# Will this change to a Trainium2 kernel pass its check?

The kernel runs 3 model parts in a row (internlm, longf, tinymoe) on the 8 cores of one Trainium2 chip. It is written with Tile and Bass and kept as a source tree under src/, which a build step joins into one file. The check builds it, runs it in the instruction-level simulator with the race detector on, and compares the outputs with a reference. The source before the change passes.

## The change

~~~diff
--- a/src/common/warm.py
+++ b/src/common/warm.py
@@ -1,3 +1,8 @@
+def start_pe(k, count, bank):
+    k.nc.tensor.wait_ge(k.s.con, 1)
+    rows = k.t.ones.unsqueeze(1).to_broadcast([128, 4, 128])
+    for _ in range(count):
+        k.nc.tensor.matmul(k.bank[bank], k.t.ones, rows, start=True, stop=True)
 def pe(k, count, bank):
     rows = k.t.ident.unsqueeze(1).to_broadcast([128, 4, 128])
     for _ in range(count):
--- a/src/longf/config.py
+++ b/src/longf/config.py
@@ -10,8 +10,9 @@
 SCALE = 0.125
 LOCAL_TILE = ({1: 0, 2: 1}, {4: 0, 3: 1})
 LOCAL_TOKEN = (0, 64, 128, 192, 128, 192, 0, 64)
-LOAD_QKV, LOAD_BO, LOAD_VEC, LOAD_BUP, LOAD_BDOWN = (BEFORE + n for n in (2, 3, 11, 12, 13))
-LOADS = 14
-BIASES = 5
+LOAD_QKV, LOAD_BO, LOAD_VEC, LOAD_BUP, LOAD_BDOWN = (BEFORE + n for n in (2, 6, 14, 15, 16))
+LOAD_BIASES = range(BEFORE + 3, BEFORE + 6)
+LOADS = 17
+B_V, B_Q, B_K = 0, 192, 384
 BIG_O, BIG_UP, BIG_DOWN = 4, 8, 10
 
--- a/src/longf/plan.py
+++ b/src/longf/plan.py
@@ -3,7 +3,7 @@
 from src.common.routes import EIGHT, SIXTEEN
 from src.common.types import BF, F32
 from src.internlm.config import LOADS as BEFORE
-from src.longf.config import BIG_DOWN, BIG_O, BIG_UP, HALF, HEADS, LOAD_QKV
+from src.longf.config import B_K, B_Q, B_V, BIG_DOWN, BIG_O, BIG_UP, HALF, HEADS, LOAD_BO
 PLACES = {
     "q": (R2, (128, 2, 256), BF), "kk": (R2 + 1024, (128, 2, 384), BF), "vv": (R2 + 2560, (128, 3, 192), BF),
     "lx": (R2 + 3712, (128, 2, 2, 3, 128), BF), "lown": (R2 + 8320, (128, 2, 3, 64), BF), "lmix": (R2 + 9088, (64, 3, 256), BF),
@@ -11,27 +11,19 @@
     "x1b": (R2 + 14464, (128, 384), BF), "x1T": (R2 + 15232, (128, 3, 2, 64), BF), "xg": (R2 + 16000, (128, 4, 3, 2, 64), BF), "hid": (R2 + 19072, (128, 6, 256), BF),
     "part2": (R2 + 22144, (128, 2, 768), BF), "got2": (R2 + 28288, (128, 4, 384), BF), "sum2": (R2 + 31360, (128, 2, 384), F32),
     "y1b": (R2 + 34432, (128, 384), BF), "rows": (R2 + 35200, (128, 1536), BF), "vec": (R2 + 38272, (128, 4, 384), BF),
-    "bqk": (R2 + 41344, (128, 4), BF), "bqf": (R2 + 41376, (128, 4), F32), "bn": (R2 + 41408, (128, 6), F32), "mv": (R2 + 41440, (128, 2), F32),
+    "bn": (R2 + 41408, (128, 6), F32), "mv": (R2 + 41440, (128, 2), F32),
     "ln": (R2 + 41472, (128, 8), F32),
     "wq2": (C, (128, 6, 192), BF), "wk2": (C + 2304, (128, 6, 192), BF), "wv2": (C + 4608, (128, 6, 192), BF), "wo2": (C + 6912, (128, 6, 768), BF),
     "wu": (C + 16128, (128, 6, 768), BF), "wd": (C + 25344, (128, 6, 768), BF), "y1": (R2 + 22144, (128, 8, 384), BF),
 }
-LOCAL = "bl bb lk lq ld la lo st pr rs ct xb xf xt xv up ge dn dc dd zz yb".split()
+LOCAL = "lk lq ld la lo st pr rs ct xb xf xt xv up ge dn dc dd zz yb".split()
 REMOTE = ["x2r0", "x2r1", "x2o", "x2h", "x3r", "x4r", "x4b", "y1c", "y1r"]
 SENT = ["x2s", "x2hs", "x3s", "x4s", "x4bs", "y1cs", "y1s"]
 def load_heads(k):
     by_chunk = lambda n: k.ins["longf_" + n].rearrange("(h p c) n -> p h c n", h=2, c=3)
     loads = [(dst.rearrange("p (h c) n -> p h c n", h=2), by_chunk(n)) for dst, n in ((k.t.wq2, "w_q"), (k.t.wk2, "w_k"), (k.t.wv2, "w_v"))]
+    loads += [(k.t.rows[64:65, at : at + 192], k.ins["longf_" + n][:].unsqueeze(0)) for at, n in ((B_V, "b_v"), (B_Q, "b_q"), (B_K, "b_k"))]
     stream.small(k.nc, k.ring, BEFORE, loads)
-def load_biases(k):
-    t, get = k.t, lambda n: k.ins["longf_" + n]
-    loads = [
-        (t.bqk[:, 0:1], get("b_q")[0:128].unsqueeze(1)), (t.bqk[:, 1:2], get("b_k")[0:128].unsqueeze(1)),
-        (t.bqk[0:64, 2:3], get("b_q")[128:192].unsqueeze(1)), (t.bqk[64:128, 2:3], get("b_k")[128:192].unsqueeze(1)),
-        (t.rows[64:65, 0:192], get("b_v")[:].unsqueeze(0)),
-    ]
-    for dst, src in loads:
-        k.nc.scalar.dma_start(dst, src).then_inc(k.s.bl, 16)
 def load_small(k):
     t, ins = k.t, k.ins
     row = lambda n, lo, hi: ins["longf_" + n][lo:hi].unsqueeze(0)
@@ -39,7 +31,7 @@
     for j, n in enumerate(("g_a", "b_a", "g_m", "b_m")):
         loads += [(t.vec[64 * h : 64 * h + 64, j], row(n, HALF * h, HALF * h + HALF).to_broadcast([64, HALF])) for h in range(2)]
     loads += [(t.rows[0:1, 0:768], row("b_up", 0, 768)), (t.rows[32:33, 0:768], row("b_down", 0, 768))]
-    stream.small(k.nc, k.ring, LOAD_QKV + 1, loads)
+    stream.small(k.nc, k.ring, LOAD_BO, loads)
 def load_big(k, j, dst, name, credits):
     src = k.ins["longf_" + name].rearrange("(c p) n -> p c n", p=128)
     stream.large(k.nc, k.big, j, [([(dst[:, c : c + 2], src[:, c : c + 2]) for c in (0, 2, 4)], credits)])
--- a/src/longf/project.py
+++ b/src/longf/project.py
@@ -2,47 +2,40 @@
 from src.common.routes import SIXTEEN
 from src.common.stream import RING
 from src.common.types import ACT, ALU
-from src.longf.config import BIASES, CHUNKS, LOAD_QKV, OWNERS, SCALE
+from src.longf.config import B_K, B_Q, B_V, CHUNKS, LOAD_BIASES, LOAD_QKV, OWNERS, SCALE
 ORDER = (1, 0)
 KBANK, QBANK = (2, 5), (3, 6)
-def bias_dve(k):
-    dve, t = k.nc.vector, k.t
-    dve.wait_ge(k.s.bl, 16 * BIASES)
-    dve.tensor_copy(t.bqf[:, 1:3], t.bqk[:, 1:3])
-    dve.tensor_scalar(t.bqf[:, 0:1], t.bqk[:, 0:1], SCALE, None, ALU.mult).then_inc(k.s.bb, 1)
 def pe(k, n):
     pe, t, s, l = k.nc.tensor, k.t, k.s, ORDER[n]
     if n == 0:
-        for j in range(LOAD_QKV - 2, LOAD_QKV + 1):
+        for j in (*range(LOAD_QKV - 2, LOAD_QKV + 1), *LOAD_BIASES):
             pe.wait_ge(k.ring[j % RING], 16 * (j // RING + 1))
-        pe.wait_ge(s.bl, 16 * BIASES)
         pe.wait_ge(s.ex, 10)
+    ones, row = t.ones[64:65, :], lambda at, lo, hi: t.rows[64:65, at + lo : at + hi]
+    kacc, qacc = k.bank[KBANK[n]], k.bank[QBANK[n]]
+    biases = [(kacc[:, 0:128], row(B_K, 0, 128), ones), (kacc[0:64, 128:256], row(B_Q, 128, 192), ones), (kacc[64:128, 128:256], row(B_K, 128, 192), ones),
+              (qacc[:, 0:128], row(B_Q, 0, 128), ones), (qacc[:, 128:320], ones, row(B_V, 0, 192))]
+    for out, left, right in biases:
+        pe.matmul(out, left, right, start=True, stop=False, skip_group_check=True)
     pe.wait_ge(getattr(s, f"x2r{l}"), SIXTEEN * OWNERS)
     x = [t.lx[:, l, c // 3, c % 3] for c in range(CHUNKS)]
-    acc = k.bank[KBANK[n]]
-    accumulate(pe, acc[:, 0:128], ((t.wk2[:, c, 0:128], x[c]) for c in range(CHUNKS)))
+    accumulate(pe, kacc[:, 0:128], ((t.wk2[:, c, 0:128], x[c]) for c in range(CHUNKS)), new=False)
     for c in range(CHUNKS):
-        pe.matmul(acc[0:64, 128:256], t.wq2[:, c, 128:192], x[c], start=c == 0, stop=c == CHUNKS - 1, skip_group_check=True)
-        last = pe.matmul(acc[64:128, 128:256], t.wk2[:, c, 128:192], x[c], start=c == 0, stop=c == CHUNKS - 1, skip_group_check=True)
+        pe.matmul(kacc[0:64, 128:256], t.wq2[:, c, 128:192], x[c], start=False, stop=c == CHUNKS - 1, skip_group_check=True)
+        last = pe.matmul(kacc[64:128, 128:256], t.wk2[:, c, 128:192], x[c], start=False, stop=c == CHUNKS - 1, skip_group_check=True)
     last.then_inc(s.lk, 1)
-    acc = k.bank[QBANK[n]]
-    accumulate(pe, acc[:, 0:128], ((t.wq2[:, c, 0:128], x[c]) for c in range(CHUNKS)))
-    bias = (t.ones[64:65, :], t.rows[64:65, 0:192])
-    accumulate(pe, acc[:, 128:320], [bias, *((x[c], t.wv2[:, c]) for c in range(CHUNKS))]).then_inc(s.lq, 1)
+    accumulate(pe, qacc[:, 0:128], ((t.wq2[:, c, 0:128], x[c]) for c in range(CHUNKS)), new=False)
+    accumulate(pe, qacc[:, 128:320], ((x[c], t.wv2[:, c]) for c in range(CHUNKS)), new=False).then_inc(s.lq, 1)
 def dve(k, n):
     dve, t, l, acc = k.nc.vector, k.t, ORDER[n], k.bank[KBANK[n]]
     here = slice(128 * l, 128 * l + 128)
-    if n == 0:
-        dve.wait_ge(k.s.bb, 1)
     dve.wait_ge(k.s.lk, n + 1)
-    dve.tensor_scalar(t.kk[:, 0, here], acc[:, 0:128], t.bqf[:, 1:2], None, ALU.add)
-    dve.tensor_scalar(t.q[0:64, 1, here], acc[0:64, 128:256], t.bqf[0:64, 2:3], SCALE, ALU.add, ALU.mult)
-    dve.tensor_scalar(t.kk[0:64, 1, here], acc[64:128, 128:256], t.bqf[64:128, 2:3], None, ALU.add).then_inc(k.s.ld, 1)
+    dve.tensor_copy(t.kk[:, 0, here], acc[:, 0:128])
+    dve.tensor_copy(t.kk[0:64, 1, here], acc[64:128, 128:256])
+    dve.tensor_scalar(t.q[0:64, 1, here], acc[0:64, 128:256], SCALE, None, ALU.mult).then_inc(k.s.ld, 1)
 def act(k, n):
     a, t, l, acc = k.nc.scalar, k.t, ORDER[n], k.bank[QBANK[n]]
-    if n == 0:
-        a.wait_ge(k.s.bb, 1)
     a.wait_ge(k.s.lq, n + 1)
-    a.activation(t.q[:, 0, 128 * l : 128 * l + 128], acc[:, 0:128], ACT.Identity, bias=t.bqf[:, 0:1], scale=SCALE)
+    a.activation(t.q[:, 0, 128 * l : 128 * l + 128], acc[:, 0:128], ACT.Copy, scale=SCALE)
     a.copy(t.vv[:, l], acc[:, 128:320]).then_inc(k.s.la, 1)
 
--- a/src/order/attention.py
+++ b/src/order/attention.py
@@ -13,6 +13,7 @@
     mplan.load_pieces(k, 0, 1)
     k.here = k.nc.sync.partition_id() == 0
 def pe(k):
+    warm.start_pe(k, 8, 6)
     for i in range(2):
         turn.pe(k, i)
         project.pe(k, i, 0, 16, ("wk", "wv"))
@@ -59,7 +60,6 @@
     for b in range(3):
         output.block_pe(k, 0, b)
 def act(k):
-    lplan.load_biases(k)
     k.nc.scalar.preload_act_table_set("natural_log_exp_and_others")
     norm.act(k, 0)
     norm.act(k, 1)
--- a/src/order/longf.py
+++ b/src/order/longf.py
@@ -30,7 +30,6 @@
     for step, u in zip("xxtxttxxtxtt", (10, 11, 10, 12, 11, 12, 13, 14, 13, 15, 14, 15)):
         (attend.exp_act if step == "x" else attend.turned_act)(k, u)
 def dve(k):
-    project.bias_dve(k)
     for n in range(2):
         project.dve(k, n)
     steps = {"m": attend.max_dve, "w": attend.weigh_dve, "o": attend.mixed_dve}
~~~

## Review

The change moves the longf q, k and v biases from the scalar queue into the shared load ring and seeds PSUM groups with them. Which lines of src/ name the load counts, the ring, the rows tile and the ones tile?

~~~text
$ grep -rnE 'LOADS|LOAD_|RING|BEFORE|t\.rows|t\.ones|"ones"|"rows"|s\.con\b|s\.ex\b|BIASES' src
src/tinymoe/gates.py:1:from src.common.stream import RING
src/tinymoe/gates.py:4:from src.tinymoe.config import EXPERTS, LOAD_GATES, TOKENS
src/tinymoe/gates.py:7:    dve.wait_ge(k.ring[LOAD_GATES % RING], 16 * (LOAD_GATES // RING + 1))
src/tinymoe/gates.py:18:    pe.matmul(k.bank[7][:, 0 : EXPERTS * TOKENS], t.ones[0:TOKENS, :], t.diag.rearrange("t e u -> t (e u)"), start=True, stop=True).then_inc(s.gq, 1)
src/tinymoe/config.py:1:from src.internlm.config import LOADS as FIRST
src/tinymoe/config.py:2:from src.longf.config import LOADS as BEFORE
src/tinymoe/config.py:10:LOAD_GATES, LOAD_GAIN = FIRST + BEFORE, FIRST + BEFORE + 1
src/tinymoe/plan.py:7:from src.tinymoe.config import BIG_PIECES, CHUNKS, LOAD_GATES, PIECES, WIDTH
src/tinymoe/plan.py:36:    stream.small(k.nc, k.ring, LOAD_GATES, [(k.t.gt, k.ins["tinymoe_gates"][:]), (k.t.gm, k.ins["tinymoe_g_m"].rearrange("(p c) -> p c", c=CHUNKS))])
src/tinymoe/enter.py:5:from src.common.stream import RING
src/tinymoe/enter.py:7:from src.tinymoe.config import CHUNKS, HALF, LOAD_GAIN, ROWS, SOURCES
src/tinymoe/enter.py:49:    pe.wait_ge(s.con, REP)
src/tinymoe/enter.py:57:    dve.wait_ge(k.ring[LOAD_GAIN % RING], 16 * (LOAD_GAIN // RING + 1))
src/internlm/turn.py:1:from src.common.stream import RING
src/internlm/turn.py:3:from src.internlm.config import CHUNKS, LOAD_GAIN, LOAD_X
src/internlm/turn.py:5:    pe, t, j = k.nc.tensor, k.t, LOAD_X[i]
src/internlm/turn.py:8:    pe.wait_ge(k.ring[j % RING], 16 * (j // RING + 1))
src/internlm/turn.py:19:        dve.wait_ge(k.ring[LOAD_GAIN % RING], 16 * (LOAD_GAIN // RING + 1))
src/internlm/norm.py:3:from src.common.stream import RING
src/internlm/norm.py:5:from src.internlm.config import LOAD_X, WIDTH
src/internlm/norm.py:7:    a, t, sq, j = k.nc.scalar, k.t, k.s.sq, LOAD_X[i]
src/internlm/norm.py:9:        a.wait_ge(k.s.con, EPS)
src/internlm/norm.py:10:    a.wait_ge(k.ring[j % RING], 16 * (j // RING + 1))
src/internlm/config.py:12:LOAD_X = (0, 6, 9, 12, 13)
src/internlm/config.py:13:LOAD_GAIN = 1
src/internlm/config.py:14:LOAD_W = {"wk": (2, 4), "wv": (3, 5), "wq": (7, 8)}
src/internlm/config.py:15:LOAD_SIN = 11
src/internlm/config.py:16:LOAD_XO = 17
src/internlm/config.py:17:LOADS = 18
src/internlm/output.py:3:from src.common.stream import BIG, PARTS, RING
src/internlm/output.py:4:from src.internlm.config import BIG_O, CHUNKS, FIRST, GROUP, LOAD_XO, OWN, STEPS, UNITS, block
src/internlm/output.py:11:        for j in range(LOAD_XO - 3, LOAD_XO + 1):
src/internlm/output.py:12:            pe.wait_ge(k.ring[j % RING], 16 * (j // RING + 1))
src/internlm/output.py:15:        pe.wait_ge(s.ex, UNITS - 1)
src/internlm/output.py:17:        pe.wait_ge(s.ex, UNITS + 6)
src/internlm/project.py:1:from src.common.stream import RING
src/internlm/project.py:3:from src.internlm.config import CHUNKS, LOAD_SIN, LOAD_W
src/internlm/project.py:15:                j = LOAD_W[w][c // 8]
src/internlm/project.py:16:                pe.wait_ge(k.ring[j % RING], 16 * (j // RING + 1))
src/internlm/project.py:25:        for j in (LOAD_SIN - 1, LOAD_SIN):
(98 lines in all)
~~~

The listing gave 40 of 98 lines: tinymoe/config.py derives LOAD_GATES from the longf LOADS, and internlm/config.py line 17 has LOADS = 18; the longf and common files were cut off. Which lines below src/longf use rows, the load names, bqf, bqk, the biases or accumulate?

~~~text
$ grep -rnE 'LOAD|RING|BEFORE|rows|ones|BIAS|bqf|bqk|s\.b[lb]\b|bias|def accumulate|accumulate\(|bank\[' src/longf
src/longf/parts.py:18:            rows = slice(64 * (peer % 2), 64 * (peer % 2) + 64)
src/longf/parts.py:20:                send(g, to_near(arm, peer), t.got2[64 * h : 64 * h + 64, me % MATES], t.part2[rows, tile, HALF * h : HALF * h + HALF], s.x4b, s.x4bs)
src/longf/config.py:1:from src.internlm.config import LOADS as BEFORE
src/longf/config.py:13:LOAD_QKV, LOAD_BO, LOAD_VEC, LOAD_BUP, LOAD_BDOWN = (BEFORE + n for n in (2, 3, 11, 12, 13))
src/longf/config.py:14:LOADS = 14
src/longf/config.py:15:BIASES = 5
src/longf/output.py:4:from src.common.stream import BIG, PARTS, RING
src/longf/output.py:5:from src.longf.config import BIG_O, CHUNKS, FIRST_UNIT, HALF, HEADS, LOAD_BO, LOAD_VEC, OWNERS, UNITS
src/longf/output.py:8:    pe.wait_ge(k.ring[LOAD_BO % RING], 16 * (LOAD_BO // RING + 1))
src/longf/output.py:13:    y = [k.bank[0][64 * h : 64 * h + 64, 0:HALF] for h in range(2)]
src/longf/output.py:15:        pe.matmul(y[h], t.ones[0:1, 0:64], t.rows[0:1, 768 + HALF * h : 768 + HALF * h + HALF], start=True, stop=False, skip_group_check=True)
src/longf/output.py:27:    dve, t, s, y = k.nc.vector, k.t, k.s, k.bank[0][:, 0:HALF]
src/longf/output.py:28:    for j in range(LOAD_VEC - 7, LOAD_VEC + 1):
src/longf/output.py:29:        dve.wait_ge(k.ring[j % RING], 16 * (j // RING + 1))
src/longf/mlp.py:4:from src.common.stream import BIG, PARTS, RING
src/longf/mlp.py:6:from src.longf.config import BIG_DOWN, BIG_UP, CHUNKS, FIRST_UNIT, HALF, HIDDEN, LOAD_BDOWN, LOAD_BUP, MATES, UNITS
src/longf/mlp.py:26:    pe, t, s, acc = k.nc.tensor, k.t, k.s, k.bank[ROWS[q]]
src/longf/mlp.py:28:        pe.wait_ge(k.ring[LOAD_BUP % RING], 16 * (LOAD_BUP // RING + 1))
src/longf/mlp.py:33:        ones = t.ones[0:1, :].unsqueeze(1).to_broadcast([1, 2, 128])
src/longf/mlp.py:34:        pe.matmul(acc[:, 256 * f : 256 * f + 256], t.rows[0:1, lo : lo + 128], ones, start=f == 0, stop=False, skip_group_check=True)
src/longf/mlp.py:40:        last = accumulate(pe, acc[:, 256 * f : 256 * f + 256], pairs, new=False)
src/longf/mlp.py:44:    k.nc.scalar.activation(k.t.hid[:, 2 * q : 2 * q + 2].rearrange("p f t -> p (f t)"), k.bank[ROWS[q]], ACT.Gelu_apprx_tanh).then_inc(k.s.ge, 1)
src/longf/mlp.py:55:            pe.wait_ge(k.ring[LOAD_BDOWN % RING], 16 * (LOAD_BDOWN // RING + 1))
src/longf/mlp.py:58:            pe.matmul(y[:, lo:hi], t.quarter[32:33, :], t.rows[32:33, lo:hi], start=True, stop=False, skip_group_check=True)
src/longf/project.py:3:from src.common.stream import RING
src/longf/project.py:5:from src.longf.config import BIASES, CHUNKS, LOAD_QKV, OWNERS, SCALE
src/longf/project.py:8:def bias_dve(k):
src/longf/project.py:10:    dve.wait_ge(k.s.bl, 16 * BIASES)
src/longf/project.py:11:    dve.tensor_copy(t.bqf[:, 1:3], t.bqk[:, 1:3])
src/longf/project.py:12:    dve.tensor_scalar(t.bqf[:, 0:1], t.bqk[:, 0:1], SCALE, None, ALU.mult).then_inc(k.s.bb, 1)
src/longf/project.py:16:        for j in range(LOAD_QKV - 2, LOAD_QKV + 1):
src/longf/project.py:17:            pe.wait_ge(k.ring[j % RING], 16 * (j // RING + 1))
src/longf/project.py:18:        pe.wait_ge(s.bl, 16 * BIASES)
src/longf/project.py:22:    acc = k.bank[KBANK[n]]
src/longf/project.py:23:    accumulate(pe, acc[:, 0:128], ((t.wk2[:, c, 0:128], x[c]) for c in range(CHUNKS)))
src/longf/project.py:28:    acc = k.bank[QBANK[n]]
src/longf/project.py:29:    accumulate(pe, acc[:, 0:128], ((t.wq2[:, c, 0:128], x[c]) for c in range(CHUNKS)))
src/longf/project.py:30:    bias = (t.ones[64:65, :], t.rows[64:65, 0:192])
src/longf/project.py:31:    accumulate(pe, acc[:, 128:320], [bias, *((x[c], t.wv2[:, c]) for c in range(CHUNKS))]).then_inc(s.lq, 1)
src/longf/project.py:33:    dve, t, l, acc = k.nc.vector, k.t, ORDER[n], k.bank[KBANK[n]]
(64 lines in all)
~~~

The first listing also showed that ones is read as a matmul operand in tinymoe/gates.py line 18. Which lines of src/common/stream.py define the small load stream and the ring depth?

~~~text
$ grep -rnE . src/common/stream.py
1:RING, BIG, PARTS = 16, 4, 3
2:def semaphores(tc):
3:    return [tc.alloc_semaphore(f"ring{n}") for n in range(RING)], [tc.alloc_semaphore(f"big{n}") for n in range(BIG)]
4:def small(nc, ring, first, loads):
5:    for j, (dst, src) in enumerate(loads, first):
6:        if j >= RING:
7:            nc.sync.wait_ge(ring[j % RING], 16 * (j // RING))
8:        nc.sync.dma_start(dst, src).then_inc(ring[j % RING], 16)
9:def large(nc, big, first, loads):
10:    for j, (parts, credits) in enumerate(loads, first):
11:        assert len(parts) == PARTS
12:        if j >= BIG:
13:            nc.sync.wait_ge(big[j % BIG], 16 * PARTS * (j // BIG))
14:        for sem, value in credits:
15:            nc.sync.wait_ge(sem, value)
16:        for dst, src in parts:
17:            nc.sync.dma_start(dst, src).then_inc(big[j % BIG], 16)
~~~

stream.py lines 1 to 8 showed RING is 16 and load j, from 16 on, waits for ring[j % 16] at 16 * (j // 16). Hazards: a second start in a bank may drop earlier seeds; ones before con 1; bank 6; load order; rows bytes. What does the start flag do to the rest of a PSUM bank?

~~~text
$ grep -rnE 'pending|zero.?region|start=True|start flag|2 ?KB|accumulat.*(bank|start)|start.*(bank|clear|flag)' docs
(library or docs, not printed)
~~~

Whether a start reaches beyond its own columns is the question that weighs most, and mlp.py line 34 starts with f == 0 alone. In src/common, which lines define accumulate, the constants, the con increments, ones and the banks?

~~~text
$ grep -rnE 'def accumulate|start=|s\.con|\bcon\b|ones|R2 =|^C =|\bR2\b.*=|bank|EPS|REP' src/common
src/common/warm.py:1:def pe(k, count, bank):
src/common/warm.py:4:        k.nc.tensor.matmul(k.bank[bank], k.t.ident, rows, start=True, stop=True)
src/common/arena.py:4:R2 = R1 + 43904
src/common/arena.py:9:C = B + 37888
src/common/arena.py:30:def banks(nc):
src/common/arena.py:31:    every = nc.alloc_psum_tensor("banks", [128, 8, 512], F32)
src/common/consts.py:8:    "ident": (CONST, (128, 128), BF), "ones": (CONST + 256, (128, 128), BF), "causal": (CONST + 512, (128, 128), BF),
src/common/consts.py:14:EPS, CAUSAL, PAIR, RANKED, REP = 4, 7, 11, 17, 19
src/common/consts.py:18:    g, t, con = k.nc.gpsimd, k.t, k.s.con
src/common/consts.py:19:    g.memset(t.ones, 1.0).then_inc(con, 1)
src/common/consts.py:20:    g.memset(t.zero, 0.0).then_inc(con, 1)
src/common/consts.py:21:    g.memset(t.eps6, 1e-6).then_inc(con, 1)
src/common/consts.py:22:    g.memset(t.eps5, 1e-5).then_inc(con, 1)
src/common/consts.py:23:    g.memset(t.pair, 0.0).then_inc(con, 1)
src/common/consts.py:24:    g.memset(t.quarter, 0.25).then_inc(con, 1)
src/common/consts.py:25:    g.wait_ge(con, 6)
src/common/consts.py:26:    g.affine_select(t.causal, t.zero, [[-1, 128]], ALU.is_ge, NEG, base=0, channel_multiplier=1).then_inc(con, 1)
src/common/consts.py:27:    g.affine_select(t.pick, t.ones[:, 0:64], [[-2, 64]], ALU.is_equal, 0.0, base=-1, channel_multiplier=1).then_inc(con, 1)
src/common/consts.py:29:        g.wait_ge(con, 8 + n)
src/common/consts.py:30:        g.affine_select(t.pair, t.pair, [[-1, 128]], ALU.not_equal, 0.5, base=off, channel_multiplier=1).then_inc(con, 1)
src/common/consts.py:34:            g.affine_select(mask, t.zero, [[-sign, 128]], ALU.is_ge, NEG, base=0, channel_multiplier=sign).then_inc(con, 1)
src/common/consts.py:36:            g.affine_select(t.place[:, 96 * h : 96 * h + 96], t.ones[:, 0:96], [[-2, 96]], ALU.is_equal, 0.0, base=64 * me - 1 - 64 * h, channel_multiplier=1).then_inc(con, 1)
src/common/consts.py:37:    g.wait_ge(con, RANKED - 2)
src/common/consts.py:39:        g.affine_select(t.place[:, lo : lo + 96], t.place[:, lo : lo + 96], [[0, 96]], ALU.is_ge, 0.0, base=base, channel_multiplier=sign).then_inc(con, 1)
src/common/consts.py:41:        g.affine_select(t.rep[:, 64 * h : 64 * h + 64], t.ones[:, 0:64], [[-1, 64]], ALU.is_equal, 0.0, base=0, channel_multiplier=1).then_inc(con, 1)
src/common/matmul.py:1:def accumulate(pe, out, pairs, new=True, done=True):
src/common/matmul.py:4:        last = pe.matmul(out, left, right, start=new and n == 0, stop=done and n == len(pairs) - 1, skip_group_check=True)
src/common/layernorm.py:10:    k.nc.tensor.matmul(paired(k), k.t.pair, k.t.mv, start=True, stop=True).then_inc(k.s.pr, 1)
src/common/layernorm.py:12:    return k.bank[4][:, 384:386]
src/common/softmax.py:9:        last = pe.matmul(s[:, lo : lo + b.shape[-1]], a, b, start=new, stop=n == len(todo) - 1, skip_group_check=True)
src/common/softmax.py:28:def turn_pe(k, u, n, bank, free):
src/common/softmax.py:34:        last = pe.transpose(bank[:, lo : lo + 128], k.t.pn[:, u % 2, lo : lo + 128], k.t.ident)
src/common/softmax.py:36:def turned(k, u, n, bank, engine):
src/common/softmax.py:41:    copy(k.t.pT[:, u % 2, 0:n], bank[:, 0:n]).then_inc(k.s.te, 1)
~~~

Consts.py line 19 makes the ones memset the first con increment, and matmul.py line 4 passes start through. Memories/02-psum.md lines 105 to 157 say that a start clears written bits over the whole bank in its quadrants. Does the simulator follow this, and do start=False matmuls then overwrite?

~~~text
$ cat -n docs/trainium-docs/memories/02-psum.md | sed -n '105,172p'
(library or docs, not printed)
~~~

The seeds now precede the x2r wait, so an earlier reader of banks 2, 3, 5 or 6 may have lost its guard. Which lines of src/internlm name a bank, an ex or a related wait?

~~~text
$ grep -rnE 'bank|BANK|s\.ex\b|UNITS|\.then_inc|wait_ge' src/internlm
src/internlm/turn.py:7:        pe.wait_ge(k.s.idl, 16)
src/internlm/turn.py:8:    pe.wait_ge(k.ring[j % RING], 16 * (j // RING + 1))
src/internlm/turn.py:12:            pe.wait_ge(k.s.xe, 2 * (i - 1) + b + 1)
src/internlm/turn.py:14:            last = pe.transpose(k.bank16[b][:, 128 * c : 128 * c + 128], chunks[:, 8 * b + c], t.ident)
src/internlm/turn.py:15:        last.then_inc(k.s.tx, 1)
src/internlm/turn.py:19:        dve.wait_ge(k.ring[LOAD_GAIN % RING], 16 * (LOAD_GAIN // RING + 1))
src/internlm/turn.py:21:        dve.wait_ge(k.s.acc, i - 1)
src/internlm/turn.py:22:    dve.wait_ge(k.s.tx, 2 * i + b + 1)
src/internlm/turn.py:24:    dve.tensor_tensor(t.hT[:, i % 2, 8 * b : 8 * b + 8], k.bank16[b].rearrange("p (c t) -> p c t", c=8), gain, ALU.mult).then_inc(k.s.xe, 1)
src/internlm/norm.py:9:        a.wait_ge(k.s.con, EPS)
src/internlm/norm.py:10:    a.wait_ge(k.ring[j % RING], 16 * (j // RING + 1))
src/internlm/norm.py:11:    a.activation(t.junk, t.x[:, i], ACT.Square, accum_out=t.ssq[:, i : i + 1]).then_inc(sq, 1)
src/internlm/norm.py:12:    a.wait_ge(sq, 3 * i + 1)
src/internlm/config.py:6:UNITS = TILES * GROUP
src/internlm/output.py:4:from src.internlm.config import BIG_O, CHUNKS, FIRST, GROUP, LOAD_XO, OWN, STEPS, UNITS, block
src/internlm/output.py:6:    lo, hi, bank = STEPS[n]
src/internlm/output.py:7:    return k.bank[bank][:, 0 : OWN * (hi - lo)].rearrange("p (b t) -> p b t", t=OWN)
src/internlm/output.py:12:            pe.wait_ge(k.ring[j % RING], 16 * (j // RING + 1))
src/internlm/output.py:14:            pe.wait_ge(k.big[j % BIG], 16 * PARTS * (j // BIG + 1))
src/internlm/output.py:15:        pe.wait_ge(s.ex, UNITS - 1)
src/internlm/output.py:17:        pe.wait_ge(s.ex, UNITS + 6)
src/internlm/output.py:19:        pe.wait_ge(s.ys, 3)
src/internlm/output.py:25:        pe.wait_ge(s.x1r0, EIGHT * CORES * GROUP)
src/internlm/output.py:26:        pe.wait_ge(s.x1r1, EIGHT * CORES * GROUP)
src/internlm/output.py:31:        last.then_inc(k.s.oo, 1)
src/internlm/output.py:34:    dve.wait_ge(k.s.oo, n + 1)
src/internlm/output.py:37:        own.then_inc(k.s.ys, 1)
src/internlm/output.py:38:    dve.tensor_copy(t.yT0[:, lo:hi], y[:, :, 0:FIRST]).then_inc(k.s.ys, 1)
src/internlm/project.py:7:    pe, t, acc = k.nc.tensor, k.t, k.bank[2 + i % 2]
src/internlm/project.py:9:        pe.wait_ge(k.s.rp, i - 1)
src/internlm/project.py:10:        pe.wait_ge(k.s.ve, i - 1)
src/internlm/project.py:13:            pe.wait_ge(k.s.xe, 2 * i + c // 8 + 1)
src/internlm/project.py:16:                pe.wait_ge(k.ring[j % RING], 16 * (j // RING + 1))
src/internlm/project.py:21:        last.then_inc(k.s.acc, 1)
src/internlm/project.py:26:            dve.wait_ge(k.ring[j % RING], 16 * (j // RING + 1))
src/internlm/project.py:28:        dve.wait_ge(k.s.ra, 2 * (i - 1))
src/internlm/project.py:29:    dve.wait_ge(k.s.sq, 3 * i + 3)
src/internlm/project.py:30:    dve.wait_ge(k.s.acc, i + 1)
src/internlm/project.py:31:    heads = k.bank[2 + i % 2][:, 0:384].rearrange("t (h e) -> t h e", h=3)
src/internlm/project.py:36:    last.then_inc(k.s.rp, 1)
(80 lines in all)
~~~

The engine orders of the attention stage decide which PE instructions and reads lie before the seeds. In which order do the engines of src/order/attention.py run, and where is load_heads issued?

~~~text
$ cat -n src/order/attention.py | sed -n '1,80p'
1	from src.common import consts, warm
2	from src.internlm import attend, gather, heads, norm, output, plan, project, turn
3	from src.longf import handover
4	from src.longf import plan as lplan
5	from src.tinymoe import plan as mplan
6	def sp(k):
7	    plan.load(k)
8	    lplan.load_heads(k)
9	    plan.load_output(k)
10	    lplan.load_output(k)
11	    lplan.load_small(k)
12	    mplan.load_small(k)
13	    mplan.load_pieces(k, 0, 1)
14	    k.here = k.nc.sync.partition_id() == 0
15	def pe(k):
16	    for i in range(2):
17	        turn.pe(k, i)
18	        project.pe(k, i, 0, 16, ("wk", "wv"))
19	    project.pe(k, 0, 0, 16, ("wq",))
20	    turn.pe(k, 2)
21	    project.pe(k, 1, 0, 16, ("wq",))
22	    for i in range(2, 5):
23	        u = 2 * (i - 2)
24	        project.pe(k, i, 0, 3)
25	        if u:
26	            attend.mix_pe(k, u - 1)
27	        heads.pe(k, i - 2)
28	        project.pe(k, i, 3, 8)
29	        attend.scores_pe(k, u)
30	        attend.scores_pe(k, u + 1)
31	        if i < 4:
32	            turn.pe(k, i + 1)
33	        project.pe(k, i, 8, 12)
34	        if i == 4:
35	            heads.pe(k, 3)
36	        attend.turn_pe(k, u)
37	        project.pe(k, i, 12, 16)
38	        attend.mix_pe(k, u)
39	        attend.turn_pe(k, u + 1)
40	    attend.scores_pe(k, 6)
41	    attend.scores_pe(k, 7)
42	    attend.mix_pe(k, 5)
43	    heads.pe(k, 4)
44	    attend.turn_pe(k, 6)
45	    attend.scores_pe(k, 8)
46	    attend.scores_pe(k, 9)
47	    attend.mix_pe(k, 6)
48	    attend.turn_pe(k, 7)
49	    warm.pe(k, 2, 6)
50	    attend.mix_pe(k, 7)
51	    warm.pe(k, 2, 6)
52	    attend.turn_pe(k, 8)
53	    attend.turn_pe(k, 9)
54	    warm.pe(k, 2, 6)
55	    attend.mix_pe(k, 8)
56	    warm.pe(k, 2, 6)
57	    attend.mix_pe(k, 9)
58	    output.begin_pe(k, 0)
59	    for b in range(3):
60	        output.block_pe(k, 0, b)
61	def act(k):
62	    lplan.load_biases(k)
63	    k.nc.scalar.preload_act_table_set("natural_log_exp_and_others")
64	    norm.act(k, 0)
65	    norm.act(k, 1)
66	    norm.act(k, 2)
67	    project.value_act(k, 0)
68	    norm.act(k, 3)
69	    for i in range(2, 5):
70	        u = 2 * (i - 2)
71	        heads.act(k, i - 2)
72	        project.value_act(k, i - 1)
73	        if i == 2:
74	            norm.act(k, 4)
75	        attend.exp_act(k, u)
76	        attend.exp_act(k, u + 1)
77	        if i == 4:
78	            heads.act(k, 3)
79	        attend.turned_act(k, u)
80	        attend.turned_act(k, u + 1)
~~~

02-psum.md line 166 answered that in the simulator a start=True matmul clears the bits of the whole bank in the 32-partition quadrants its output touches, and that a start=False matmul overwrites where a bit is clear; by line 169 a matmul with skip_group_check=True is left out of the group check. Attention.py line 8 issues load_heads. Which internlm lines choose banks for scores, mixes, heads and STEPS, and who reads them?

~~~text
$ grep -rnE 'bank\[|bank16\[|^STEPS|STEPS =|BANKS?\b|s\.(ex|te|oo|ys|ra|rp|ve|mx|tk)\b|"R2|R2 \+ 3[45]' src/internlm
src/internlm/turn.py:14:            last = pe.transpose(k.bank16[b][:, 128 * c : 128 * c + 128], chunks[:, 8 * b + c], t.ident)
src/internlm/turn.py:24:    dve.tensor_tensor(t.hT[:, i % 2, 8 * b : 8 * b + 8], k.bank16[b].rearrange("p (c t) -> p c t", c=8), gain, ALU.mult).then_inc(k.s.xe, 1)
src/internlm/config.py:11:STEPS = ((0, 3, 0), (3, 6, 1), (6, 8, 1))
src/internlm/output.py:7:    return k.bank[bank][:, 0 : OWN * (hi - lo)].rearrange("p (b t) -> p b t", t=OWN)
src/internlm/output.py:15:        pe.wait_ge(s.ex, UNITS - 1)
src/internlm/output.py:17:        pe.wait_ge(s.ex, UNITS + 6)
src/internlm/output.py:19:        pe.wait_ge(s.ys, 3)
src/internlm/output.py:31:        last.then_inc(k.s.oo, 1)
src/internlm/output.py:34:    dve.wait_ge(k.s.oo, n + 1)
src/internlm/output.py:37:        own.then_inc(k.s.ys, 1)
src/internlm/output.py:38:    dve.tensor_copy(t.yT0[:, lo:hi], y[:, :, 0:FIRST]).then_inc(k.s.ys, 1)
src/internlm/project.py:7:    pe, t, acc = k.nc.tensor, k.t, k.bank[2 + i % 2]
src/internlm/project.py:9:        pe.wait_ge(k.s.rp, i - 1)
src/internlm/project.py:10:        pe.wait_ge(k.s.ve, i - 1)
src/internlm/project.py:28:        dve.wait_ge(k.s.ra, 2 * (i - 1))
src/internlm/project.py:31:    heads = k.bank[2 + i % 2][:, 0:384].rearrange("t (h e) -> t h e", h=3)
src/internlm/project.py:36:    last.then_inc(k.s.rp, 1)
src/internlm/project.py:40:    engine.wait_ge(k.s.rp, i + 1)
src/internlm/project.py:42:    engine.tensor_tensor(qk[:, :, 64 * half : 64 * half + 64], rot[:, 2 * half], rot[:, 2 * half + 1], ALU.add if half else ALU.subtract).then_inc(k.s.ra, 1)
src/internlm/project.py:46:    a.wait_ge(k.s.rp, i + 1)
src/internlm/project.py:47:    a.activation(t.v[:, i], k.bank[2 + i % 2][:, 384:512], ACT.Copy, scale=t.rms[:, i : i + 1]).then_inc(k.s.ve, 1)
src/internlm/attend.py:6:        return i, g, 128 * (i + 1), k.bank[5 + g], k.bank16[4]
src/internlm/attend.py:8:    return i, g, 640, two.rearrange("p b n -> p (b n)"), k.bank16[1 if g else 4]
src/internlm/attend.py:14:        free = [(k.s.ex, u - 1)] if u >= 2 else []
src/internlm/attend.py:16:        free = [] if g == 0 else [(k.s.ve, TILES)]
src/internlm/attend.py:26:    free = [(k.s.ex, 9)] if u == 9 else [(k.s.te, u), (k.s.ke, min(u // GROUP + 1, 3))]
src/internlm/attend.py:32:    softmax.mix_pe(k, u, k.bank[7][:, 0:128], [k.t.v[:, j] for j in range(i + 1)], [(k.s.ve, i + 1), (k.s.me, u)])
src/internlm/attend.py:35:    softmax.mixed(k, u, k.bank[7][:, 0:128], k.t.mine[:, i, 128 * g : 128 * g + 128], k.nc.vector)
src/internlm/deliver.py:6:    pe.wait_ge(s.ys, 4)
src/internlm/deliver.py:10:            last = pe.transpose(k.bank16[bank][0:n, 128 * b : 128 * b + 128], src[:, b], t.ident)
src/internlm/deliver.py:17:        src = k.bank16[bank][0:rows]
src/internlm/heads.py:4:    return k.bank16[4 if i < 3 else 1][:, 0:384].rearrange("e (h t) -> e h t", h=3)
src/internlm/heads.py:8:        pe.wait_ge(k.s.te, 2 * i)
src/internlm/heads.py:13:    pe.wait_ge(k.s.ra, 2 * (i + 1))
~~~

The engine order after attention decides what stands between the last users of banks 2, 3, 5 and 6 and the early seeds. In which order do the engines run in src/order/longf.py?

~~~text
$ cat -n src/order/longf.py | sed -n '1,60p'
1	from src.common import warm
2	from src.longf import attend, handover, plan, project, scatter
3	from src.tinymoe import plan as mplan
4	def sp(k):
5	    mplan.load_pieces(k, 1, 3)
6	    plan.load_up(k)
7	    mplan.load_pieces(k, 3, 4)
8	def pe(k):
9	    warm.pe(k, 20, 6)
10	    for n in range(2):
11	        project.pe(k, n)
12	    for u in (10, 11, 12):
13	        attend.scores_pe(k, u)
14	    attend.turn_pe(k, 10)
15	    attend.turn_pe(k, 11)
16	    attend.mix_pe(k, 10)
17	    attend.turn_pe(k, 12)
18	    attend.mix_pe(k, 11)
19	    attend.mix_pe(k, 12)
20	    for u in (13, 14, 15):
21	        attend.scores_pe(k, u)
22	    attend.turn_pe(k, 13)
23	    for u in (14, 15):
24	        attend.turn_pe(k, u)
25	        attend.mix_pe(k, u - 1)
26	    attend.mix_pe(k, 15)
27	def act(k):
28	    for n in range(2):
29	        project.act(k, n)
30	    for step, u in zip("xxtxttxxtxtt", (10, 11, 10, 12, 11, 12, 13, 14, 13, 15, 14, 15)):
31	        (attend.exp_act if step == "x" else attend.turned_act)(k, u)
32	def dve(k):
33	    project.bias_dve(k)
34	    for n in range(2):
35	        project.dve(k, n)
36	    steps = {"m": attend.max_dve, "w": attend.weigh_dve, "o": attend.mixed_dve}
37	    for step, u in zip("mmwmwowoommwmwowoo", (10, 11, 10, 12, 11, 10, 12, 11, 12, 13, 14, 13, 15, 14, 13, 15, 14, 15)):
38	        steps[step](k, u)
39	def pool(k):
40	    handover.sent_pool(k)
41	    handover.halo_pool(k)
42	    scatter.pool(k)
43	PROGRAMS = (sp, pool, pe, act, dve)
~~~

The longf PE order is warm in bank 6, then project; attend.py shows g picking bank 5 + g, and deliver.py transposes into a bank the lines did not name. Which internlm lines place tiles in R2 near rows, define two, and name the exp functions?

~~~text
$ grep -rnE '\bR2\b|\btwo\b|softmax\.|\bbank\b.*(in|=)|PIECES|STEPS' src/internlm
src/internlm/config.py:11:STEPS = ((0, 3, 0), (3, 6, 1), (6, 8, 1))
src/internlm/output.py:4:from src.internlm.config import BIG_O, CHUNKS, FIRST, GROUP, LOAD_XO, OWN, STEPS, UNITS, block
src/internlm/output.py:6:    lo, hi, bank = STEPS[n]
src/internlm/output.py:7:    return k.bank[bank][:, 0 : OWN * (hi - lo)].rearrange("p (b t) -> p b t", t=OWN)
src/internlm/output.py:9:    pe, t, s, y, (lo, hi, _) = k.nc.tensor, k.t, k.s, blocks(k, n), STEPS[n]
src/internlm/output.py:28:    t, (lo, hi, _) = k.t, STEPS[n]
src/internlm/output.py:33:    dve, t, y, (lo, hi, _) = k.nc.vector, k.t, blocks(k, n), STEPS[n]
src/internlm/project.py:31:    heads = k.bank[2 + i % 2][:, 0:384].rearrange("t (h e) -> t h e", h=3)
src/internlm/project.py:47:    a.activation(t.v[:, i], k.bank[2 + i % 2][:, 384:512], ACT.Copy, scale=t.rms[:, i : i + 1]).then_inc(k.s.ve, 1)
src/internlm/attend.py:7:    two = k.every[:, 0:2] if g == 0 else k.every[:, 2:4]
src/internlm/attend.py:8:    return i, g, 640, two.rearrange("p b n -> p (b n)"), k.bank16[1 if g else 4]
src/internlm/attend.py:18:    softmax.scores_pe(k, u, s, [(q, keys[:, lo : min(lo + 512, n)], lo) for lo in range(0, n, 512)], [(k.t.causal, n - 128)], free)
src/internlm/attend.py:20:    softmax.max_dve(k, u, where(k, u)[3], where(k, u)[2])
src/internlm/attend.py:22:    softmax.exp_act(k, u, where(k, u)[3], where(k, u)[2])
src/internlm/attend.py:24:    softmax.weigh_dve(k, u, where(k, u)[2])
src/internlm/attend.py:27:    softmax.turn_pe(k, u, where(k, u)[2], where(k, u)[4], free)
src/internlm/attend.py:29:    softmax.turned(k, u, where(k, u)[2], where(k, u)[4], k.nc.scalar)
src/internlm/attend.py:32:    softmax.mix_pe(k, u, k.bank[7][:, 0:128], [k.t.v[:, j] for j in range(i + 1)], [(k.s.ve, i + 1), (k.s.me, u)])
src/internlm/attend.py:35:    softmax.mixed(k, u, k.bank[7][:, 0:128], k.t.mine[:, i, 128 * g : 128 * g + 128], k.nc.vector)
src/internlm/deliver.py:8:    for src, bank, n in ((t.yT, 2, 128), (t.yT0, 3, FIRST)):
src/internlm/deliver.py:15:    for n, (dst, bank, rows) in enumerate(((t.yn, 2, 128), (t.yn0, 3, FIRST))):
~~~

Deliver.py lines 8 and 15 name banks 2 and 3; what their next user waits for remains open for the early seeds. Which banks does src/internlm/deliver.py fill, and what does it wait for?

~~~text
$ cat -n src/internlm/deliver.py | sed -n '1,40p'
1	from src.common.exchange import send
2	from src.common.routes import CORES, EIGHT, IDS, rank, to_any
3	from src.internlm.config import BLOCKS, FIRST, GROUP, columns_of, tile_of
4	def pe(k):
5	    pe, t, s = k.nc.tensor, k.t, k.s
6	    pe.wait_ge(s.ys, 4)
7	    pe.wait_ge(s.ge, 2)
8	    for src, bank, n in ((t.yT, 2, 128), (t.yT0, 3, FIRST)):
9	        for b in range(BLOCKS):
10	            last = pe.transpose(k.bank16[bank][0:n, 128 * b : 128 * b + 128], src[:, b], t.ident)
11	        last.then_inc(s.nt, 1)
12	def act(k):
13	    a, t, s = k.nc.scalar, k.t, k.s
14	    a.wait_ge(s.x1s, 8 * GROUP * (8 + 2 * 4))
15	    for n, (dst, bank, rows) in enumerate(((t.yn, 2, 128), (t.yn0, 3, FIRST))):
16	        a.wait_ge(s.nt, n + 1)
17	        src = k.bank16[bank][0:rows]
18	        a.copy(dst[:, 0:384].rearrange("t (q b) -> t b q", b=3), src[:, 0:384].rearrange("t (b q) -> t b q", b=3))
19	        a.copy(dst[:, 384:1024], src[:, 384:1024]).then_inc(s.nv, 1)
20	def pool(k, ranks):
21	    g, t, s = k.nc.gpsimd, k.t, k.s
22	    for arm in g.switch_core_id(n=IDS):
23	        me = rank(arm)
24	        if me not in ranks:
25	            continue
26	        g.wait_ge(s.nv, 2)
27	        first = FIRST * (tile_of(me) - 1)
28	        for lo, at, n in columns_of(me):
29	            send(g, to_any(arm, 0), t.y0[128 * tile_of(me) : 128 * tile_of(me) + 128, lo : lo + n], t.yn[:, at : at + n], s.y0r, s.y0s)
30	            send(g, to_any(arm, 0), t.y0[first : first + FIRST, lo : lo + n], t.yn0[:, at : at + n], s.y0r, s.y0s)
31	def arrived_sp(k):
32	    sp, s = k.nc.sync, k.s
33	    sp.wait_ge(s.y0s, EIGHT * 4)
34	    for arm in sp.switch_core_id(n=IDS):
35	        if rank(arm) == 0:
36	            sp.wait_ge(s.y0r, EIGHT * CORES * 4)
37	    sp.clobber_nop([sp.lower_ap(k.t.y0)])
38	    sp.nop().then_inc(s.y0d, 1)
~~~

Deliver.py line 7 waits for ge 2 before using banks 2 and 3, and its lines 8 and 15 name those banks; the R2 pattern matched no src/internlm line. The exp function's ex increment was not opened. Does the check show the lost bias seeds as wrong values?

## Verdict

1. The change issues every q, k and v bias as a start=True matmul ahead of the x2r wait, then accumulates with start=False; skip_group_check=True leaves these matmuls out of the simulator's group check.
2. Formerly each group in a bank finished before the next start, except the two in separate quadrants, and bqf supplied the q and k biases afterwards.
3. 02-psum.md lines 156 and 166: a start clears the written bits of the whole bank in its quadrants. In kacc, the seeds of [0:64, 128:256] and [64:128, 128:256] clear the bits of columns 0:128. In qacc, the v seed of columns 128:320 clears those of the q seed. Matmul.py line 4 passes start=False, so the first product overwrites both seeds. K and q biases 0 to 127 are lost. A k bias adds one constant per query, which softmax likely cancels; the lost q bias changes the scores.
4. Ones: consts.py line 19 makes it the first con increment.
5. Ring: stream.py lines 5 to 8 make load 21, 22 or 23 wait for its slot's earlier load; PE waits for 32 in slots 5 to 7. Tinymoe derives LOAD_GATES from LOADS.
6. Banks: ex 10 likely covers the scores readers; deliver.py line 7 waits for ge 2. The ex increment and handover.py were not read, so a data race stays open but weighs less.
7. Rows: src/internlm has no R2 line; other tenants were not read.

Forecast: wrong values.

## The check

~~~text
tile_stack_internlm_longf_tinymoe.py: 44 modules, 1523 lines
Relative error of output 0 in the simulator: 3.439e-03
Relative error of output 1 in the simulator: 3.979e-02
Relative error of output 2 in the simulator: 4.183e-02
E   AssertionError: relative error 3.979459e-02 > 2e-2 in output 1
E   assert 0.039794586520126775 < 0.02
1 failed
~~~

## Finding the cause

The check answered with wrong values: relative error 3.979e-02 above 2e-2 in output 1, and output 2 has 4.183e-02. The lost seeds are the likely cause. How do the seed loop and the accumulations now stand in src/longf/project.py, with all their start flags?

~~~text
$ cat -n src/longf/project.py | sed -n '1,45p'
1	from src.common.matmul import accumulate
2	from src.common.routes import SIXTEEN
3	from src.common.stream import RING
4	from src.common.types import ACT, ALU
5	from src.longf.config import B_K, B_Q, B_V, CHUNKS, LOAD_BIASES, LOAD_QKV, OWNERS, SCALE
6	ORDER = (1, 0)
7	KBANK, QBANK = (2, 5), (3, 6)
8	def pe(k, n):
9	    pe, t, s, l = k.nc.tensor, k.t, k.s, ORDER[n]
10	    if n == 0:
11	        for j in (*range(LOAD_QKV - 2, LOAD_QKV + 1), *LOAD_BIASES):
12	            pe.wait_ge(k.ring[j % RING], 16 * (j // RING + 1))
13	        pe.wait_ge(s.ex, 10)
14	    ones, row = t.ones[64:65, :], lambda at, lo, hi: t.rows[64:65, at + lo : at + hi]
15	    kacc, qacc = k.bank[KBANK[n]], k.bank[QBANK[n]]
16	    biases = [(kacc[:, 0:128], row(B_K, 0, 128), ones), (kacc[0:64, 128:256], row(B_Q, 128, 192), ones), (kacc[64:128, 128:256], row(B_K, 128, 192), ones),
17	              (qacc[:, 0:128], row(B_Q, 0, 128), ones), (qacc[:, 128:320], ones, row(B_V, 0, 192))]
18	    for out, left, right in biases:
19	        pe.matmul(out, left, right, start=True, stop=False, skip_group_check=True)
20	    pe.wait_ge(getattr(s, f"x2r{l}"), SIXTEEN * OWNERS)
21	    x = [t.lx[:, l, c // 3, c % 3] for c in range(CHUNKS)]
22	    accumulate(pe, kacc[:, 0:128], ((t.wk2[:, c, 0:128], x[c]) for c in range(CHUNKS)), new=False)
23	    for c in range(CHUNKS):
24	        pe.matmul(kacc[0:64, 128:256], t.wq2[:, c, 128:192], x[c], start=False, stop=c == CHUNKS - 1, skip_group_check=True)
25	        last = pe.matmul(kacc[64:128, 128:256], t.wk2[:, c, 128:192], x[c], start=False, stop=c == CHUNKS - 1, skip_group_check=True)
26	    last.then_inc(s.lk, 1)
27	    accumulate(pe, qacc[:, 0:128], ((t.wq2[:, c, 0:128], x[c]) for c in range(CHUNKS)), new=False)
28	    accumulate(pe, qacc[:, 128:320], ((x[c], t.wv2[:, c]) for c in range(CHUNKS)), new=False).then_inc(s.lq, 1)
29	def dve(k, n):
30	    dve, t, l, acc = k.nc.vector, k.t, ORDER[n], k.bank[KBANK[n]]
31	    here = slice(128 * l, 128 * l + 128)
32	    dve.wait_ge(k.s.lk, n + 1)
33	    dve.tensor_copy(t.kk[:, 0, here], acc[:, 0:128])
34	    dve.tensor_copy(t.kk[0:64, 1, here], acc[64:128, 128:256])
35	    dve.tensor_scalar(t.q[0:64, 1, here], acc[0:64, 128:256], SCALE, None, ALU.mult).then_inc(k.s.ld, 1)
36	def act(k, n):
37	    a, t, l, acc = k.nc.scalar, k.t, ORDER[n], k.bank[QBANK[n]]
38	    a.wait_ge(k.s.lq, n + 1)
39	    a.activation(t.q[:, 0, 128 * l : 128 * l + 128], acc[:, 0:128], ACT.Copy, scale=SCALE)
40	    a.copy(t.vv[:, l], acc[:, 128:320]).then_inc(k.s.la, 1)
~~~

The change also moves the longf q and k biases into row 64 of rows, so that row is another thing to verify. Which lines of the changed src/longf/plan.py write rows, and at which partitions and columns do they write?

~~~text
$ grep -rnE 'rows|B_V|LOAD_BO' src/longf/plan.py
6:from src.longf.config import B_K, B_Q, B_V, BIG_DOWN, BIG_O, BIG_UP, HALF, HEADS, LOAD_BO
13:    "y1b": (R2 + 34432, (128, 384), BF), "rows": (R2 + 35200, (128, 1536), BF), "vec": (R2 + 38272, (128, 4, 384), BF),
25:    loads += [(k.t.rows[64:65, at : at + 192], k.ins["longf_" + n][:].unsqueeze(0)) for at, n in ((B_V, "b_v"), (B_Q, "b_q"), (B_K, "b_k"))]
30:    loads = [(t.rows[0:1, 768:1536], row("b_o", 0, 768))]
33:    loads += [(t.rows[0:1, 0:768], row("b_up", 0, 768)), (t.rows[32:33, 0:768], row("b_down", 0, 768))]
34:    stream.small(k.nc, k.ring, LOAD_BO, loads)
~~~

Project.py line 19 starts all five seeds, and plan.py line 25 writes partition 64 of rows, apart from partitions 0 and 32 that lines 30 and 33 write, so these loads do not overwrite one another there. Does a start on the first seed of each bank alone bring back the bias and let the check pass?

The message names a relative error of 3.979e-02 in output 1 against a limit of 2e-2. In src/longf/project.py, lines 18 and 19 of the change issue all five bias seeds with start=True. A start clears the written bits of its whole bank in the quadrants it writes. In qacc, the v seed on columns 128:320 follows the q seed on columns 0:128 and clears its bits. In kacc, the two 64-partition seeds on columns 128:256 together clear the bits of the k seed on columns 0:128. The accumulations of lines 22 and 27 use start=False, find clear bits and overwrite, so the first 128 k and q biases are lost. The k loss likely cancels in the softmax, but the q loss does not.

~~~diff
--- a/src/longf/project.py
+++ b/src/longf/project.py
@@ -15,8 +15,8 @@
     kacc, qacc = k.bank[KBANK[n]], k.bank[QBANK[n]]
     biases = [(kacc[:, 0:128], row(B_K, 0, 128), ones), (kacc[0:64, 128:256], row(B_Q, 128, 192), ones), (kacc[64:128, 128:256], row(B_K, 128, 192), ones),
               (qacc[:, 0:128], row(B_Q, 0, 128), ones), (qacc[:, 128:320], ones, row(B_V, 0, 192))]
-    for out, left, right in biases:
-        pe.matmul(out, left, right, start=True, stop=False, skip_group_check=True)
+    for j, (out, left, right) in enumerate(biases):
+        pe.matmul(out, left, right, start=j in (0, 3), stop=False, skip_group_check=True)
     pe.wait_ge(getattr(s, f"x2r{l}"), SIXTEEN * OWNERS)
     x = [t.lx[:, l, c // 3, c % 3] for c in range(CHUNKS)]
     accumulate(pe, kacc[:, 0:128], ((t.wk2[:, c, 0:128], x[c]) for c in range(CHUNKS)), new=False)
~~~

The check likely passes. Seeds 0 and 3 each write 128 partitions and clear the bits of their whole bank; the other seeds find clear bits, overwrite and set them, and the later products add to every seed. The errors of outputs 1 and 2 likely fall below 2e-2.

~~~text
tile_stack_internlm_longf_tinymoe.py: 44 modules, 1523 lines
Relative error of output 0 in the simulator: 3.439e-03
Relative error of output 1 in the simulator: 5.694e-03
Relative error of output 2 in the simulator: 6.728e-03
1 passed
~~~

## Why

In src/longf/project.py each call of pe issued its five bias seeds with start=True ahead of its products. By docs/trainium-docs/memories/02-psum.md, in the simulator a start=True matmul clears the written bits of the whole 2 KiB bank in each 32-partition quadrant its output touches, and a start=False matmul overwrites an element whose bit is clear. In qacc the v seed cleared the q seed's bits; in kacc the two seeds on columns 128:256 cleared those of columns 0:128. The first products then overwrote both seeds. With start=True on seeds 0 and 3 alone, output 1's error fell from 3.979e-02 to 5.694e-03 and the check passed. The patch altered both banks, so the runs do not separate them. In these projections, starts amid an unfinished group sharing bank and quadrants failed; starts after that group's last product, or one start per bank on its first seed, held.

Read before the verdict: docs/trainium-docs/memories/02-psum.md:105-172, src/order/attention.py:1-80, src/order/longf.py:1-60, src/internlm/deliver.py:1-40.
